# Will this change to a Trainium2 kernel pass its check?

The kernel runs 3 model parts in a row (wan, longf, mobilellm) on the 8 cores of one Trainium2 chip. It is written with Tile and Bass and kept as a source tree under src/, which a build step joins into one file. The check builds it, runs it in the instruction-level simulator with the race detector on, and compares the outputs with a reference. The source before the change passes.

## The change

~~~diff
--- a/src/schedule.py
+++ b/src/schedule.py
@@ -14,7 +14,7 @@
 from src.wan import weights as w_weights
 from src.wan.tokens import own, rows_of
 FIRST, LAST = w_plan.STAGES[0], m_plan.STAGES[-1]
-GROUPS_OF_LOADS = ("load_a", "load_c0", "load_x0", "load_x1", "load_x2", "load_b", "load_c", "load_d", "load_e", "load_f", "load_g", "load_h", "load_i", "load_j", "load_k", "load_l")
+GROUPS_OF_LOADS = ("load_a", "load_c0", *(f"load_x{i}" for i in range(4)), "load_b", "load_c", "load_d", "load_e", "load_f", "load_g", "load_h", "load_i", "load_j", "load_k", "load_l")
 def begin(kit):
     sync, act = (kit.nc.sync, kit.pid_sp), (kit.nc.scalar, kit.pid_act)
     with section(kit, "loads") as s:
@@ -23,6 +23,9 @@
         s.prefetch(1, kit.nc.scalar)
         s.prefetch(1, kit.nc.sync)
         norm.load(kit, s, 1, act, sync)
+        norm.load(kit, s, 2, act, sync)
+        mod.load_vectors(kit, s, kit.nc.sync)
+        consts.load_halves(kit, s, kit.nc.sync)
 def late_loads(kit):
     with section(kit, "late loads") as s:
         s.load("load_e", kit.sb["x_own"], own(kit.sb["x_own"], kit.ins["wan_x"], kit.pid_sp))
@@ -39,8 +42,8 @@
         w_bias.load_late(kit, s, kit.nc.sync)
     w_attention.run(kit)
     late_loads(kit)
-    mod.gates(kit)
     cross.run(kit)
+    mod.spread(kit)
     cross_output.run(kit)
     with section(kit, "longf loads") as s:
         w_bias.load_down(kit, s)
--- a/src/wan/memkv.py
+++ b/src/wan/memkv.py
@@ -2,7 +2,7 @@
 from src.wan import config as C
 from src.wan.bias import bias_row
 def feature_major(kit):
-    return kit.sb["x_half0"][:, 0, :].rearrange("p (k f) -> p k f", f=128)
+    return kit.sb["x_tile0"][:].rearrange("p (k f) -> p k f", f=128)
 def project(kit, s, name, psum):
     mem_t = feature_major(kit)
     bias_row(kit, psum, f"b_{name}")
@@ -25,7 +25,7 @@
         s.act.did(nc.scalar.activation(feature_major(kit)[:, 4 * q:4 * q + 4, :], kit.bank16(4 + q)[:, 0:512].rearrange("p (a b) -> p a b", a=4), ACT.Copy))
         s.touch(s.act, 4 + q)
     s.finish(s.pe, sb["mem"], sb["ident"])
-    s.finish(s.act, sb["x_half0"])
+    s.finish(s.act, sb["x_tile0"])
 def keys(kit, s, psum):
     nc, sb = kit.nc, kit.sb
     project(kit, s, "ck", psum)
--- a/src/wan/mod.py
+++ b/src/wan/mod.py
@@ -87,28 +87,37 @@
             s.finish(s.dve, sb["mod_b"], sb["mod_b_row"])
             s.finish(s.pe, sb["cond"], sb["ident_f"])
 def sums(kit, s):
-    nc, sb, psum = kit.nc, kit.sb, kit.bank(0)[:, 0:48]
+    nc, sb, psum, dve = kit.nc, kit.sb, kit.bank(0)[:, 0:48], s.dve
     for i in range(2):
         add_up(kit, s, sb["mod_b_rows"][:, i, :], psum[:, 24 * i:24 * i + 24])
-    s.dve.after(s.pe)
+    dve.after(s.pe)
     order = lambda x, names: x.rearrange(f"p ({names} b) -> p t i b", t=2, i=2)
-    n = s.dve.did(nc.vector.tensor_tensor(
+    dve.did(nc.vector.tensor_tensor(
         out=order(sb["mod"][:, 24:72], "t i"), in0=order(psum, "i t"), in1=order(sb["vecs"][:, 24:72], "t i"), op=ALU.add))
+    dve.after(dve)
+    n = dve.did(nc.vector.tensor_copy(sb["gate_cols"][:], sb["mod"][:, 24:36]))
+    dve.did(nc.vector.tensor_scalar(out=sb["mod"][:, 48:60], in0=sb["mod"][:, 48:60], scalar1=1.0, scalar2=None, op0=ALU.add))
     s.finish(s.pe, sb["halves"], sb["mod_b_rows"])
+    s.finish(dve, sb["mod"], sb["vecs"])
     return n
-def gates(kit):
+def gates(kit, s, ready):
+    nc, sb, (pe, act) = kit.nc, kit.sb, (s.pe, s.act)
+    pe.after(s.dve, ready)
+    for b in range(12):
+        out = kit.bank(b // 4)[:, b % 4 * 128:b % 4 * 128 + 128]
+        last = nc.tensor.matmul(out, lhsT=sb["gate_cols"][:, b:b + 1].to_broadcast([128, 128]), rhs=sb["ident"][:], start=True, stop=True)
+    act.after(pe, pe.did(last))
+    for c in range(3):
+        act.did(nc.scalar.activation(sb["gate2"][:, c * 512:c * 512 + 512], kit.bank(c), ACT.Copy))
+    n, rows = act.n, kit.bank(3)[0:12, 0:128]
+    act.after(pe, pe.did(nc.tensor.transpose(rows, sb["mod"][:, 60:72], sb["ident_f"][:])))
+    act.did(nc.scalar.activation(sb["gate_rows"][:], rows, ACT.Copy))
+    s.finish(act, sb["gate_rows"], sb["gate2"])
+    s.finish(pe, sb["mod"], sb["gate_cols"], sb["ident_f"])
+    return n
+def spread(kit):
     nc, sb = kit.nc, kit.sb
-    with section(kit, "wan gates") as s:
-        pe, dve, psum = s.pe, s.dve, kit.bank(1)[0:12, 0:256]
-        pe.after(dve, sums(kit, s))
-        for a, at in enumerate((24, 60)):
-            last = nc.tensor.transpose(psum[:, 128 * a:128 * a + 128], sb["mod"][:, at:at + 12], sb["ident_f"][:])
-        s.finish(dve, sb["gate_rows"], kit.ps[0], n=empty_rows(kit, dve, sb["gate_rows"][:], psum, (pe, pe.did(last))))
-        dve.did(nc.vector.tensor_scalar(out=sb["mod"][:, 48:60], in0=sb["mod"][:, 48:60], scalar1=1.0, scalar2=None, op0=ALU.add))
-        s.finish(dve, sb["mod"], sb["vecs"])
-        s.finish(pe, sb["mod"], sb["ident_f"])
-    line = nc.dram_tensor("wan_gates", [2, C.D], BF)
-    nc.sync.dma_start(out=line[:, :].rearrange("a (b f) -> b a f", f=128), in_=sb["gate_rows"][:])
-    for a, name in enumerate(("gate2", "gate5")):
-        nc.sync.dma_start(out=sb[name][:], in_=line[a, :].partition_broadcast(128))
+    line = nc.dram_tensor("wan_gate", [1, C.D], BF)
+    nc.sync.dma_start(out=line[0, :].rearrange("(b f) -> b f", f=128), in_=sb["gate_rows"][:])
+    nc.sync.dma_start(out=sb["gate5"][:], in_=line[0, :].partition_broadcast(128))
 
--- a/src/wan/norm.py
+++ b/src/wan/norm.py
@@ -5,20 +5,19 @@
 from src.common.warm import warm
 from src.wan import bias, config as C, mod
 from src.wan.tokens import half
-def load(kit, s, i, *queues, count=1):
-    x = kit.sb[f"x_half{i // 2}"]
+def load(kit, s, i, *queues):
+    x = kit.sb[f"x_tile{i}"]
     for j, (engine, pid) in enumerate(queues):
-        parts = half(x[:, i % 2:i % 2 + count, :], kit.ins["wan_x"], pid % 2, i, count)
-        s.load(f"load_x{i}", x, parts[j::len(queues)], engine)
+        s.load(f"load_x{i}", x, half(x[:].unsqueeze(1), kit.ins["wan_x"], pid % 2, i, 1)[j::len(queues)], engine)
 def load_rope(kit, s, engine, pid):
     for name in ("cos", "sin"):
         s.load("load_d", kit.sb[name], half(kit.sb[name], kit.ins[f"wan_{name}"], pid % 2, 0, 4), engine)
 def tile(kit, i):
-    return kit.sb[f"x_half{i // 2}"][:, i % 2, :]
+    return kit.sb[f"x_tile{i}"][:]
 class Measure:
     def __init__(self, kit, s):
         self.kit, self.s, self.roots = kit, s, {}
-        self.st = [kit.sb[f"ln_stat{i // 2}"][:, 21 * (i % 2):21 * (i % 2) + 21] for i in range(C.TILES)]
+        self.st = [kit.sb[f"ln_stat{i}"][:] for i in range(C.TILES)]
     def look(self, i):
         for c in range(3):
             stats(self.s, tile(self.kit, i), self.st[i], c, 3)
@@ -39,22 +38,20 @@
             nc.scalar.preload_act_table_set(EXP_SET)
             rows = mod.first(kit, s)
             s.sp.after(s.act, rows)
-            load(kit, s, 2, (nc.sync, kit.pid_sp), (nc.scalar, kit.pid_act), count=2)
-            mod.load_vectors(kit, s, nc.sync)
-            consts.load_halves(kit, s, nc.sync)
+            load(kit, s, 3, (nc.sync, kit.pid_sp), (nc.scalar, kit.pid_act))
             bias.load(kit, s)
             s.prefetch(2)
             for i in range(2):
                 x.root(i, x.look(i))
                 x.divide(i)
-            s.arrived(s.pe, "load_a")
             mod.vectors(kit, s)
             bias.load_gains(kit, s)
             load_rope(kit, s, nc.sync, kit.pid_sp)
             s.load("load_b", sb["mem"], [(sb["mem"][:], kit.ins["wan_mem"][:, :])])
             consts.load_pick(kit, s, nc.sync, kit.pid_sp)
-            s.finish(s.dve, sb["ln_stat0"], sb["x_half0"])
-            s.finish(s.act, sb["ln_stat0"], sb["eps6"])
+            stats = [sb[f"ln_stat{i}"] for i in range(2)]
+            s.finish(s.dve, *stats, *(sb[f"x_tile{i}"] for i in range(2)))
+            s.finish(s.act, *stats, sb["eps6"])
 class Turned:
     def __init__(self, kit, s):
         self.kit, self.s, self.turned, self.emptied, self.free = kit, s, {}, {}, {}
@@ -93,9 +90,10 @@
         self.s.pe.after(*self.emptied[b, k])
     def finish(self):
         s, sb = self.s, self.kit.sb
-        s.finish(s.pe, sb["x_half0"], sb["x_half1"], sb["ident"], sb["ident_f"], sb["halves"], sb["mod_a_rows"], sb["heat"])
-        s.finish(s.dve, sb["mod"], sb["h_t0"], sb["h_t1"], sb["x_half1"], sb["ln_stat1"])
-        s.finish(s.act, sb["mod"], sb["h_t0"], sb["h_t1"], sb["ln_stat1"], sb["eps6"])
+        stats = [sb[f"ln_stat{i}"] for i in (2, 3)]
+        s.finish(s.pe, *(sb[f"x_tile{i}"] for i in range(C.TILES)), sb["ident"], sb["ident_f"], sb["halves"], sb["mod_a_rows"], sb["heat"])
+        s.finish(s.dve, sb["mod"], sb["h_t0"], sb["h_t1"], *(sb[f"x_tile{i}"] for i in (2, 3)), *stats)
+        s.finish(s.act, sb["mod"], sb["h_t0"], sb["h_t1"], *stats, sb["eps6"])
 def rope_tables(kit, s):
     nc, sb = kit.nc, kit.sb
     for a in range(2):
--- a/src/wan/output.py
+++ b/src/wan/output.py
@@ -1,5 +1,5 @@
 from src.common.base import ACT, ALU
-from src.wan import config as C
+from src.wan import config as C, mod
 from src.wan.wide import Wide, blocks, cut, turn
 ORDER = [3 * g + h for h in range(3) for g in range(4)]
 PARTS = ((5, 0, 512), (6, 512, 512), (7, 1024, 256), (4, 1280, 256))
@@ -8,11 +8,16 @@
     return kit.sb[f"mix_all{k % 3}"][:, 2 * (k // 3):2 * (k // 3) + 2, :]
 def run(kit, s, queries):
     nc, sb, (pe, dve, act) = kit.nc, kit.sb, (s.pe, s.dve, s.act)
+    summed = mod.sums(kit, s)
+    w = Wide(kit, s, "o", PARTS, ORDER, lambda k: block(kit, k))
+    w.bias()
+    w.all(0, 2)
+    gated = mod.gates(kit, s, summed)
+    left = act.n
     s.claim(dve, sb["x1"], sb["x1_b"], sb["q2"], *(sb[f"q2_t{c}"] for c in range(3)))
     s.claim(act, *(sb[f"x1_t{c}"] for c in range(3)), sb["cq"], sb["p2"], sb["p2_t"])
-    w = Wide(kit, s, "o", PARTS, ORDER, lambda k: block(kit, k))
-    w.bias()
-    w.all(0, 8)
+    w.all(2, 8)
+    dve.after(act, gated)
     ends = [w.end(i, 8) for i in range(len(PARTS))]
     w.drop(hold=True)
     s.refill(pe, ends[0])
@@ -33,6 +38,7 @@
             act.after(pe, n)
             turned[c] = act.did(nc.scalar.activation(sb[f"x1_t{c}"][:], blocks(p), ACT.Copy))
             s.touch(act, TURNS[c])
+    pe.after(act, left)
     turned_part(0, 0, 4, 0, True)
     queries.bias()
     turned_part(1, 4, 4, 1, True)
--- a/src/wan/plan.py
+++ b/src/wan/plan.py
@@ -6,7 +6,7 @@
     ("vec_rows", [93, 128], BF, "w_mod", "w_ln"), ("vecs", [128, 93], F32, "w_mod", "w_up"),
     ("mod_a", [128, 12], F32, "w_mod", "w_ln"), ("mod_a_row", [12, 1, 128], F32, "w_mod", "w_q"), ("mod_a_rows", [96, 1, 128], F32, "w_mod", "w_q"),
     ("mod_b", [128, 24], F32, "w_attn", "w_attn"), ("mod_b_row", [12, 2, 128], F32, "w_attn", "w_mix"), ("mod_b_rows", [96, 2, 128], F32, "w_attn", "w_o"),
-    ("gate_rows", [12, 2, 128], BF, "w_o", "w_cross"),
+    ("gate_rows", [12, 128], BF, "w_o", "w_co"), ("gate_cols", [128, 12], BF, "w_o", "w_o"),
     ("mod", [128, 72], F32, "w_mod", "w_co"),
     ("mem", [128, D], BF, "w_mod", "w_q"), 
     ("mk", [128, G], BF, "w_qkv", "w_qkv"), ("memkv", [128, 6, 128], BF, "w_qkv", "w_o"),
@@ -14,7 +14,7 @@
     ("brow", [128, D], BF, "w_attn", "w_cq"), ("brow_g", [128, 768], BF, "w_mod", "w_qkv"),
     ("g_q", [128, G], BF, "w_mod", "w_qkv"), ("g_k", [128, G], BF, "w_mod", "w_qkv"), ("g_ck", [128, G], BF, "w_mod", "w_qkv"),
     ("g_cq", [128, D], BF, "w_attn", "w_cq"),
-    ("x_half0", [128, 2, D], BF, "w_mod", "w_qkv"), ("x_half1", [128, 2, D], BF, "w_mod", "w_q"), *((f"ln_stat{j}", [128, 42], F32, "w_mod", "w_q") for j in range(2)), *((f"h_t{b}", [128, KT, 256], BF, "w_q", "w_qkv") for b in range(2)),
+    *((f"x_tile{i}", [128, D], BF, "w_mod", "w_q" if i else "w_qkv") for i in range(TILES)), *((f"ln_stat{i}", [128, 21], F32, "w_mod", "w_q") for i in range(TILES)), *((f"h_t{b}", [128, KT, 256], BF, "w_q", "w_qkv") for b in range(2)),
     ("cos", [128, TILES, 64], BF, "w_mod", "w_q"), ("sin", [128, TILES, 64], BF, "w_mod", "w_q"),
     ("cos2", [128, TILES, 64, 2], BF, "w_q", "w_qkv"), ("sin2", [128, TILES, 64, 2], BF, "w_q", "w_qkv"),
     ("raw", [128, 2, G], BF, "w_q", "w_qkv"), ("rope_a", [128, 2, G], BF, "w_q", "w_qkv"), ("rope_b", [128, 2, G], BF, "w_q", "w_qkv"),
@@ -28,7 +28,7 @@
     ("prob_wide", [128, 3, 1024], BF, "w_attn", "w_attn"), ("prob_t_wide", [128, 3, 1024], BF, "w_attn", "w_attn"),
     ("diag", [128, 3, 2, 128], BF, "w_attn", "m_attn"), ("att_stat", [128, 24], F32, "w_attn", "m_attn"),
     *((f"mix{h}", [128, 8, 64], BF, "w_attn", "w_mix") for h in range(3)), *((f"mix_all{h}", [128, 8, 64], BF, "w_attn", "w_o") for h in range(3)),
-    ("x_own", [128, D], BF, "w_attn", "w_o"), ("gate2", [128, D], BF, "w_attn", "w_o"), ("gate5", [128, D], BF, "w_attn", "l_o"),
+    ("x_own", [128, D], BF, "w_attn", "w_o"), ("gate2", [128, D], BF, "w_o", "w_o"), ("gate5", [128, D], BF, "w_co", "l_o"),
     ("x1", [128, D], F32, "w_o", "w_up"), ("b_co", [128, D], BF, "w_attn", "w_o"), ("b_down", [128, D], BF, "w_up", "w_up"), ("x1_b", [128, D], BF, "w_o", "w_o"), *((f"x1_t{c}", [128, 4, 128], BF, "w_o", "w_cq") for c in range(3)),
     ("q2", [128, D], BF, "w_o", "w_cq"), *((f"q2_t{c}", [128, 4, 128], BF, "w_o", "w_cross") for c in range(3)), ("cq", [128, 4], F32, "w_o", "w_cross"),
     ("p2", [128, H, 256], BF, "w_o", "w_cross"), ("p2_t", [128, 2 * H, 128], BF, "w_o", "w_cross"),
--- a/src/wan/qkv.py
+++ b/src/wan/qkv.py
@@ -61,15 +61,16 @@
             pe, act, dve = s.pe, s.act, s.dve
             tables = norm.rope_tables(kit, s)
             s.claim(s.pool, sb["sum_k_row"])
-            ready, seen = tiles.begin(), x.look(2)
+            x.root(2, x.look(2))
+            ready, seen = tiles.begin(), x.look(3)
             act.after(act, ready)
             for k in range(BY_ACT):
                 tiles.modulate(0, k, act)
-            x.root(2, seen)
+                if k == 2:
+                    x.root(3, seen)
             dve.after(act, ready)
             for k in range(BY_ACT, C.KT):
                 tiles.modulate(0, k, dve)
-            x.root(3, x.look(3))
             for i in (2, 3):
                 x.divide(i)
             divided = dve.n
@@ -127,7 +128,7 @@
             rotated_all(kit, s, "g_q")
             s.finish(act, sb["v_own"], sb["rstd"], sb["eps6"])
             s.finish(dve, sb["rstd"], sb["diag_k"], sb["ident"])
-            s.finish(pe, sb["x_half0"], sb["sum_k_rows"], sb["pick_k"], kit.ps[3])
+            s.finish(pe, sb["x_tile0"], sb["sum_k_rows"], sb["pick_k"], kit.ps[3])
 def diagonal(kit, s, out, column):
     return s.dve.did(kit.nc.vector.tensor_scalar(out=out, in0=kit.sb["ident"][:], scalar1=column, scalar2=None, op0=ALU.mult))
 def feature_major(kit, s, which, name, banks, diag, ready=(), free=()):
@@ -183,5 +184,5 @@
             s.touch(act, 7)
             s.finish(act, sb["memkv"], sb["eps6"], rstd)
             s.finish(dve, sb["diag_q"], sb["diag_m"], rstd)
-            s.finish(pe, sb["h_t0"], sb["h_t1"], sb["ones_sq"], sb["brow_g"], sb["x_half0"], sb["rot"], sb["sum_rows"], sb["pick"], sb["ident"], sb["mk"], sb["diag_k"], sb["diag_q"], sb["diag_m"], *kit.ps)
+            s.finish(pe, sb["h_t0"], sb["h_t1"], sb["ones_sq"], sb["brow_g"], sb["x_tile0"], sb["rot"], sb["sum_rows"], sb["pick"], sb["ident"], sb["mk"], sb["diag_k"], sb["diag_q"], sb["diag_m"], *kit.ps)
 
~~~

## Review

The diff moves the gate work from its own section into run of src/wan/output.py, with new semaphore counts and banks 0 to 3. What do the lines around that hunk order on PE, DVE and Activation, and which banks does the later code use?

~~~text
$ cat -n src/wan/output.py | sed -n '1,75p'
1	from src.common.base import ACT, ALU
2	from src.wan import config as C
3	from src.wan.wide import Wide, blocks, cut, turn
4	ORDER = [3 * g + h for h in range(3) for g in range(4)]
5	PARTS = ((5, 0, 512), (6, 512, 512), (7, 1024, 256), (4, 1280, 256))
6	TURNS = (3, 5, 6)
7	def block(kit, k):
8	    return kit.sb[f"mix_all{k % 3}"][:, 2 * (k // 3):2 * (k // 3) + 2, :]
9	def run(kit, s, queries):
10	    nc, sb, (pe, dve, act) = kit.nc, kit.sb, (s.pe, s.dve, s.act)
11	    s.claim(dve, sb["x1"], sb["x1_b"], sb["q2"], *(sb[f"q2_t{c}"] for c in range(3)))
12	    s.claim(act, *(sb[f"x1_t{c}"] for c in range(3)), sb["cq"], sb["p2"], sb["p2_t"])
13	    w = Wide(kit, s, "o", PARTS, ORDER, lambda k: block(kit, k))
14	    w.bias()
15	    w.all(0, 8)
16	    ends = [w.end(i, 8) for i in range(len(PARTS))]
17	    w.drop(hold=True)
18	    s.refill(pe, ends[0])
19	    ready = []
20	    for i, end in enumerate(ends):
21	        cols = w.columns(i)
22	        dve.after(pe, end)
23	        dve.did(nc.vector.tensor_tensor(out=sb["x1"][:, cols], in0=w.psum(i), in1=sb["gate2"][:, cols], op=ALU.mult))
24	        s.touch(dve, PARTS[i][0])
25	        dve.after(dve)
26	        ready.append(dve.did(nc.vector.tensor_tensor(out=sb["x1_b"][:, cols], in0=sb["x1"][:, cols], in1=sb["x_own"][:, cols], op=ALU.add)))
27	    turned = {}
28	    def turned_part(c, k, count, part, last):
29	        p = kit.bank16(TURNS[c])
30	        pe.after(dve, ready[part])
31	        n = turn(kit, s, k, sb["x1_b"], p[:, 128 * (k % 4):], count)
32	        if last:
33	            act.after(pe, n)
34	            turned[c] = act.did(nc.scalar.activation(sb[f"x1_t{c}"][:], blocks(p), ACT.Copy))
35	            s.touch(act, TURNS[c])
36	    turned_part(0, 0, 4, 0, True)
37	    queries.bias()
38	    turned_part(1, 4, 4, 1, True)
39	    pe.after(act, turned[0])
40	    queries.all(0, 2)
41	    turned_part(2, 8, 2, 2, False)
42	    turned_part(2, 10, 2, 3, True)
43	    dve.after(dve)
44	    for c in range(3):
45	        dve.did(nc.vector.tensor_tensor(out=sb["x1"][:, cut(c)], in0=sb["x1"][:, cut(c)], in1=sb["x_own"][:, cut(c)], op=ALU.add))
46	    dve.after(dve)
47	    for c in range(3):
48	        dve.did(nc.vector.tensor_tensor(out=sb["x1"][:, cut(c)], in0=sb["x1"][:, cut(c)], in1=sb["b_co"][:, cut(c)], op=ALU.add))
49	    s.finish(dve, sb["x1"], sb["x_own"], sb["gate2"], sb["b_co"])
50	    s.finish(pe, *(sb[f"mix_all{h}"] for h in range(3)), sb["x1_b"])
51	    s.finish(act, *(sb[f"x1_t{c}"] for c in range(3)))
52	    return turned
~~~

Lines 6 and 28 to 42 show that the turns use banks 3, 5 and 6 through PE, and line 23 reads gate2 on DVE; the claims of lines 11 and 12 stand before the output sums of line 15. From the diff's did and after, called on lines such as s.dve, and its s.finish, s.claim and s.touch: where in src are these defined?

~~~text
$ grep -rnE 'def (did|after|finish|claim|touch|refill|section|load|arrived|prefetch|bank|bank16|tile|release|hand|root|look|divide|add_up|empty_rows|half)\b|^class ' src
src/wan/down.py:34:class Own:
src/wan/down.py:59:    def finish(self):
src/wan/tokens.py:3:def half(dst, src, t, first, count):
src/wan/norm.py:8:def load(kit, s, i, *queues, count=1):
src/wan/norm.py:16:def tile(kit, i):
src/wan/norm.py:18:class Measure:
src/wan/norm.py:22:    def look(self, i):
src/wan/norm.py:27:    def root(self, i, seen):
src/wan/norm.py:30:    def divide(self, i):
src/wan/norm.py:58:class Turned:
src/wan/norm.py:70:    def bank(self, b, k):
src/wan/norm.py:94:    def finish(self):
src/wan/bias.py:3:def load(kit, s):
src/wan/cross.py:6:class Cross:
src/wan/mod.py:30:def empty_rows(kit, line, rows, psum, n):
src/wan/mod.py:32:def add_up(kit, s, rows, psum):
src/wan/mod.py:71:class Second:
src/wan/wide.py:3:class Wide:
src/wan/up.py:19:        def half(m, t):
src/mobilellm/project.py:4:class Tiles:
src/mobilellm/project.py:87:    def finish(self):
src/mobilellm/enter.py:6:def load(kit, s, engine):
src/mobilellm/hidden.py:6:class Hidden:
src/common/base.py:17:class Kit:
src/common/base.py:21:    def bank(self, b):
src/common/base.py:25:    def bank16(self, b):
src/common/arena.py:38:class Arena:
src/common/lines.py:2:class Line:
src/common/lines.py:5:    def did(self, inst, by=1):
src/common/lines.py:9:    def after(self, line, n=None):
src/common/lines.py:11:class Section:
src/common/lines.py:17:    def finish(self, line, *tensors, n=None):
src/common/lines.py:19:    def claim(self, line, *tensors):
src/common/lines.py:21:    def touch(self, line, *banks):
src/common/lines.py:24:    def load(self, group, tensor, parts, engine=None, reads=()):
src/common/lines.py:32:    def arrived(self, line, group):
src/common/lines.py:46:    def release(self, name):
src/common/lines.py:48:    def refill(self, line=None, n=None, upto=None, pace=None):
src/common/lines.py:59:    def prefetch(self, count, engine=None):
src/common/lines.py:83:def section(kit, name):
(55 lines in all)
~~~

The listing places the line, section, claim, touch, finish and load definitions in src/common/lines.py. What exactly does each of them order, and how do a claim, a group of loads and a touch bind to slots?

~~~text
$ cat -n src/common/lines.py | sed -n '1,80p'
1	from contextlib import contextmanager
2	class Line:
3	    def __init__(self, engine, sem):
4	        self.engine, self.sem, self.n = engine, sem, 0
5	    def did(self, inst, by=1):
6	        inst.then_inc(self.sem, by)
7	        self.n += by
8	        return self.n
9	    def after(self, line, n=None):
10	        self.engine.wait_ge(line.sem, line.n if n is None else n)
11	class Section:
12	    def __init__(self, kit):
13	        nc, sem = kit.nc, kit.sems
14	        self.kit, self.done, self.loaded, self.read, self.groups, self.touched, self.recent = kit, {}, {}, {}, {}, {}, []
15	        self.pe, self.dve, self.act = Line(nc.tensor, sem["pe"]), Line(nc.vector, sem["dve"]), Line(nc.scalar, sem["act"])
16	        self.pool, self.sp = Line(nc.gpsimd, sem["pool"]), Line(nc.sync, sem["sp"])
17	    def finish(self, line, *tensors, n=None):
18	        self.done.setdefault((line.sem, line.n if n is None else n), []).extend(t[:] for t in tensors)
19	    def claim(self, line, *tensors):
20	        line.engine.clobber_nop([line.engine.lower_ap(t[:]) for t in tensors])
21	    def touch(self, line, *banks):
22	        for bank in banks:
23	            self.touched[line.sem, bank // 2] = line.n
24	    def load(self, group, tensor, parts, engine=None, reads=()):
25	        engine = engine or self.kit.nc.sync
26	        sem = self.kit.sems[group]
27	        entry = self.groups.setdefault(group, [sem, 0, []])
28	        for dst, src in parts:
29	            engine.dma_start(out=dst, in_=src).then_inc(sem, 16)
30	            entry[1] += 16
31	        entry[2] += [tensor, *reads]
32	    def arrived(self, line, group):
33	        line.engine.wait_ge(*self.groups[group][:2])
34	    def weights(self, name, line=None):
35	        stream = self.kit.stream
36	        slot = stream.slot(name)
37	        if slot in self.loaded:
38	            (line or self.pe).engine.wait_ge(stream.sems[slot], self.loaded[slot])
39	        return stream.get(name)
40	    def drop(self, name, line=None, n=None, hold=False):
41	        stream, line = self.kit.stream, line or self.pe
42	        self.read[stream.slot(name)] = (line, line.n if n is None else n)
43	        stream.release(name)
44	        if not hold:
45	            self.refill()
46	    def release(self, name):
47	        self.kit.stream.release(name)
48	    def refill(self, line=None, n=None, upto=None, pace=None):
49	        stream = self.kit.stream
50	        if line:
51	            self.sp.after(line, n)
52	        while (slot := stream.free(upto)) is not None:
53	            if slot in self.read:
54	                self.sp.after(*self.read[slot])
55	            if pace and len(self.recent) >= pace:
56	                self.sp.engine.wait_ge(*self.recent[-pace])
57	            self.loaded[slot] = stream.issue(self.loaded.get(slot, 0))
58	            self.recent.append((stream.sems[slot], self.loaded[slot]))
59	    def prefetch(self, count, engine=None):
60	        stream = self.kit.stream
61	        for _ in range(count):
62	            slot = stream.free(None)
63	            self.loaded[slot] = stream.issue(engine=engine)
64	    def keep(self, *names, line=None):
65	        stream, line = self.kit.stream, line or self.pe
66	        for name in names:
67	            self.read[stream.slot(name)] = (line, line.n)
68	    def close(self):
69	        stream = self.kit.stream
70	        for slot, (line, n) in self.read.items():
71	            if slot not in self.loaded:
72	                self.finish(line, stream.slots[slot], n=n)
73	        for (sem, pair), n in self.touched.items():
74	            self.done.setdefault((sem, n), []).append(self.kit.ps[pair][:])
75	        for line in (self.pe, self.dve, self.act, self.pool, self.sp):
76	            if line.n:
77	                self.done.setdefault((line.sem, line.n), [])
78	        for sem, n, tensors in self.groups.values():
79	            self.done.setdefault((sem, n), []).extend(t[:] for t in tensors)
80	        for slot, n in self.loaded.items():
~~~

The same listing places Kit, bank and bank16 in src/common/base.py; the diff writes kit.bank(0) to kit.bank(3) from the output section. How are banks and sb tensors obtained and what do they bind to?

~~~text
$ cat -n src/common/base.py | sed -n '1,75p'
1	from concourse import bass, mybir
2	BF, F32, U8 = mybir.dt.bfloat16, mybir.dt.float32, mybir.dt.uint8
3	ALU, ACT, AX = mybir.AluOpType, mybir.ActivationFunctionType, mybir.AxisListType
4	PE, DVE, SCALAR, POOL, SP = (
5	    mybir.EngineType.PE, mybir.EngineType.DVE, mybir.EngineType.Activation, mybir.EngineType.Pool, mybir.EngineType.SP,
6	)
7	CORES = 8
8	GROUPS = [list(range(CORES))]
9	EXP_SET, RSQRT_SET = "natural_log_exp_and_others", "abs_reciprocal_sqrt_and_small"
10	HEADS_FROM = 2
11	SIZE = {BF: 2, F32: 4, U8: 1}
12	def nbytes(shape, dtype):
13	    n = SIZE[dtype]
14	    for d in shape[1:]:
15	        n *= d
16	    return n
17	class Kit:
18	    def __init__(self, tc, ins, outs):
19	        self.tc, self.nc, self.ins, self.outs = tc, tc.nc, ins, outs
20	        self.sb, self.stream, self.turn, self.collected = None, None, 0, 0
21	    def bank(self, b):
22	        return self.ps[b // 2][:, (b % 2) * 512:(b % 2) * 512 + 512]
23	    def pair(self, p):
24	        return self.ps[p][:, :]
25	    def bank16(self, b):
26	        return self.bank(b).bitcast(BF)
27	def head_group(pid):
28	    return (pid + 6 - HEADS_FROM) % 6
29	def ds(start, size):
30	    return bass.ds(start, size)
~~~

The same listing places empty_rows and add_up in src/wan/mod.py, both used in the functions that the diff rewrites. Which lines, tiles and waits do they use, and where does the old gate work get its inputs?

~~~text
$ cat -n src/wan/mod.py | sed -n '1,80p'
1	from src.common.base import ACT, ALU, BF
2	from src.common.exchange import gather
3	from src.common.lines import section
4	from src.wan import config as C
5	def load_cond(kit, s, engine):
6	    s.load("load_l", kit.sb["cond_row"], [(kit.sb["cond_row"][:], kit.ins["wan_cond"][:, :])], engine)
7	def load_vectors(kit, s, engine):
8	    sb, ins = kit.sb, kit.ins
9	    rows, blocks = sb["vec_rows"], lambda x: x.rearrange("(a b) -> a b", b=128)
10	    s.load("load_a", rows, [
11	        (rows[0:72, :], blocks(ins["wan_b_mod"][:])), (rows[72:89, :], blocks(ins["wan_b_up"][0:2176])),
12	        (rows[89:90, :], blocks(ins["wan_b_up"][2112:2240])), (rows[90:93, :], blocks(ins["wan_b_v"][:])),
13	    ], engine)
14	def partial(kit, s, names, per, blocks, psum, last_of_all=True):
15	    views = [s.weights(n) for n in names]
16	    for b in blocks:
17	        for k in range(3):
18	            w = views[k // per][:, k % per, b * 128:b * 128 + 128]
19	            last = kit.nc.tensor.matmul(psum[:, b:b + 1], lhsT=w, rhs=kit.sb["cond"][:, k:k + 1], start=k == 0, stop=k == 2)
20	    s.pe.did(last)
21	    for n in names if last_of_all else ():
22	        s.drop(n, hold=True)
23	def empty_cols(kit, line, cols, psum, n):
24	    line.after(*n)
25	    return line.did(line.engine.tensor_copy(cols, psum) if line.engine is kit.nc.vector else line.engine.activation(cols, psum, ACT.Copy))
26	def turn_cols(kit, s, cols, psum):
27	    for i in range(cols.shape[1] // 12):
28	        last = kit.nc.tensor.transpose(psum[:, 128 * i:128 * i + 128], cols[:, 12 * i:12 * i + 12], kit.sb["ident_f"][:])
29	    return s.pe.did(last)
30	def empty_rows(kit, line, rows, psum, n):
31	    return empty_cols(kit, line, rows, psum.rearrange("p (a f) -> p a f", a=rows.shape[1]), n)
32	def add_up(kit, s, rows, psum):
33	    return s.pe.did(kit.nc.tensor.matmul(psum, lhsT=rows, rhs=kit.sb["halves"][:], start=True, stop=True))
34	def condition(kit, s):
35	    nc, sb, (pe, act), cond = kit.nc, kit.sb, (s.pe, s.act), kit.bank(7)[:, 0:3]
36	    for k in range(3):
37	        last = nc.tensor.matmul(cond[:, k:k + 1], lhsT=sb["cond_row"][0:1, k * 128:k * 128 + 128], rhs=sb["ones_sq"][0:1, 0:1], start=True, stop=True)
38	    act.after(pe, pe.did(last))
39	    act.did(nc.scalar.activation(sb["cond"][:], cond, ACT.Silu))
40	    s.finish(act, kit.ps[3])
41	    s.finish(pe, sb["cond_row"], sb["ones_sq"])
42	def vectors(kit, s):
43	    nc, sb, vecs = kit.nc, kit.sb, kit.bank16(6)[:, 0:93]
44	    s.dve.after(s.pe, s.pe.did(nc.tensor.transpose(vecs, sb["vec_rows"][:, :], sb["ident"][0:93, 0:93])))
45	    s.dve.did(nc.vector.tensor_copy(sb["vecs"][:], vecs))
46	    s.dve.after(s.dve)
47	    s.dve.did(nc.vector.tensor_scalar(out=sb["vecs"][:, 12:24], in0=sb["vecs"][:, 12:24], scalar1=1.0, scalar2=None, op0=ALU.add))
48	    s.finish(s.dve, sb["vecs"], kit.ps[3])
49	    s.finish(s.pe, sb["vec_rows"], sb["ident"])
50	def first(kit, s):
51	    sb, (pe, act) = kit.sb, (s.pe, s.act)
52	    cols, rows = kit.bank(5)[:, 0:12], kit.bank(4)[0:12, 0:128]
53	    pe.after(act, 1)
54	    partial(kit, s, ["w_mod_a0", "w_mod_a1"], 2, range(12), cols)
55	    pe.after(act, empty_cols(kit, act, sb["mod_a"][:], cols, (pe, pe.n)))
56	    n = empty_rows(kit, act, sb["mod_a_row"][:], rows, (pe, turn_cols(kit, s, sb["mod_a"][:], rows)))
57	    s.finish(act, sb["mod_a"], sb["mod_a_row"], kit.ps[2])
58	    s.finish(pe, sb["cond"], sb["ident_f"])
59	    return n
60	def rows(kit, name):
61	    flat = lambda x: x[:].rearrange("p a f -> p (a f)")
62	    return flat(kit.sb[f"{name}_rows"]), flat(kit.sb[f"{name}_row"])
63	def spread_first(kit):
64	    return gather(kit, [rows(kit, "mod_a")], "R p f -> S (R p) f")
65	def apply_first(kit, s, psum):
66	    nc, sb = kit.nc, kit.sb
67	    nc.tensor.matmul(psum, lhsT=sb["mod_a_rows"][:, 0, :], rhs=sb["halves"][:], start=True, stop=False)
68	    s.act.after(s.pe, s.pe.did(nc.tensor.matmul(psum, lhsT=sb["ident_f"][:], rhs=sb["vecs"][:, 0:24], start=False, stop=True)))
69	    s.finish(s.pe, sb["vecs"])
70	    return s.act.did(nc.scalar.activation(sb["mod"][:, 0:24], psum, ACT.Copy))
71	class Second:
72	    def __init__(self, kit, s):
73	        self.kit, self.s, self.freed = kit, s, {}
74	        self.cols, self.rows = kit.bank(6)[:, 0:24], kit.bank(7)[0:12, 0:256]
75	    def step(self, n, place):
76	        kit, sb, s = self.kit, self.kit.sb, self.s
77	        if (n, place) == (0, "last"):
78	            partial(kit, s, ["w_mod_b0", "w_mod_b1", "w_mod_b2"], 1, range(24), self.cols)
79	            self.summed = s.pe.n
80	        if (n, place) == (1, "middle"):
~~~

Lines 17 to 31 of src/common/lines.py show finish, touch and load keyed on semaphore counts, while claim issues a clobber_nop without a count, and base.py lines 21 to 26 map banks 0 and 1 to pair 0, 2 and 3 to pair 1. Lines 44 to 48 of mod.py need vec_rows before the PE transpose, and the diff drops that wait. What does the section's close and entry in src/common/lines.py wait for?

~~~text
$ cat -n src/common/lines.py | sed -n '76,130p'
76	            if line.n:
77	                self.done.setdefault((line.sem, line.n), [])
78	        for sem, n, tensors in self.groups.values():
79	            self.done.setdefault((sem, n), []).extend(t[:] for t in tensors)
80	        for slot, n in self.loaded.items():
81	            self.done.setdefault((stream.sems[slot], n), []).append(stream.slots[slot][:])
82	@contextmanager
83	def section(kit, name):
84	    s = Section(kit)
85	    with kit.tc.tile_critical(name=name, done=s.done):
86	        yield s
87	        s.close()
~~~

Mod.py lines 32 and 33 show add_up as one PE matmul reading halves. Hazard candidates now are: vec_rows and halves before their load, banks 0 to 3 under the gates, gate2 written before read. From the diff's Wide, bias and all: what do these PE instructions read and write and when is their count taken?

~~~text
$ cat -n src/wan/wide.py | sed -n '1,60p'
1	from src.wan import config as C
2	from src.wan.bias import bias_row
3	class Wide:
4	    def __init__(self, kit, s, name, parts, order, lhs, opened=False):
5	        self.kit, self.s, self.name, self.parts, self.order, self.lhs, self.opened, self.views = kit, s, name, parts, order, lhs, opened, {}
6	    def psum(self, i):
7	        return self.kit.bank(self.parts[i][0])[:, 0:self.parts[i][2]]
8	    def columns(self, i):
9	        return slice(self.parts[i][1], self.parts[i][1] + self.parts[i][2])
10	    def bias(self):
11	        for i, (_, first, n) in enumerate(self.parts):
12	            bias_row(self.kit, self.psum(i), f"b_{self.name}", first, n)
13	        self.opened = True
14	    def step(self, i, j):
15	        if j // 2 not in self.views:
16	            self.views[j // 2] = self.s.weights(f"w_{self.name}{j // 2}")
17	        w = self.views[j // 2][:, j % 2, self.columns(i)]
18	        return self.kit.nc.tensor.matmul(self.psum(i), lhsT=self.lhs(self.order[j]), rhs=w, start=j == 0 and not self.opened, stop=j == C.KT - 1)
19	    def all(self, lo, hi):
20	        for j in range(lo, hi):
21	            for i in range(len(self.parts)):
22	                self.step(i, j)
23	    def end(self, i, first):
24	        for j in range(first, C.KT):
25	            last = self.step(i, j)
26	        return self.s.pe.did(last)
27	    def drop(self, hold=False, first=0):
28	        for i in range(first, C.KT // 2):
29	            self.s.drop(f"w_{self.name}{i}", hold=hold)
30	def turn(kit, s, k, src, psum, count=4):
31	    for j in range(count):
32	        last = kit.nc.tensor.transpose(psum[:, j * 128:(j + 1) * 128], src[:, (k + j) * 128:(k + j + 1) * 128], kit.sb["ident"][:])
33	    return s.pe.did(last)
34	def cut(c, n=512):
35	    return slice(c * n, (c + 1) * n)
36	def blocks(psum, n=4):
37	    return psum[:, 0:128 * n].rearrange("p (a b) -> p a b", a=n)
~~~

The diff also moves gates out of src/schedule.py, adds loads there, and places spread after cross.run. Which sections enclose output.run and the new loads, and what runs before them?

~~~text
$ cat -n src/schedule.py | sed -n '1,75p'
1	from contextlib import ExitStack
2	from src import landing
3	from src.common import consts
4	from src.common.arena import Arena
5	from src.common.base import BF, POOL, SP, Kit
6	from src.common.exchange import collect, on_rank0
7	from src.common.lines import section
8	from src.common.stream import Stream
9	from src.longf import attend as l_attend, down as l_down, enter as l_enter, output as l_output, plan as l_plan, up as l_up
10	from src.longf import weights as l_weights
11	from src.mobilellm import attend as m_attend, down as m_down, enter as m_enter, output as m_output, plan as m_plan
12	from src.mobilellm import up as m_up, weights as m_weights
13	from src.wan import attention as w_attention, bias as w_bias, cross, cross_output, down, mod, norm, plan as w_plan, qkv, up
14	from src.wan import weights as w_weights
15	from src.wan.tokens import own, rows_of
16	FIRST, LAST = w_plan.STAGES[0], m_plan.STAGES[-1]
17	GROUPS_OF_LOADS = ("load_a", "load_c0", "load_x0", "load_x1", "load_x2", "load_b", "load_c", "load_d", "load_e", "load_f", "load_g", "load_h", "load_i", "load_j", "load_k", "load_l")
18	def begin(kit):
19	    sync, act = (kit.nc.sync, kit.pid_sp), (kit.nc.scalar, kit.pid_act)
20	    with section(kit, "loads") as s:
21	        norm.load(kit, s, 0, act, sync)
22	        mod.load_cond(kit, s, kit.nc.sync)
23	        s.prefetch(1, kit.nc.scalar)
24	        s.prefetch(1, kit.nc.sync)
25	        norm.load(kit, s, 1, act, sync)
26	def late_loads(kit):
27	    with section(kit, "late loads") as s:
28	        s.load("load_e", kit.sb["x_own"], own(kit.sb["x_own"], kit.ins["wan_x"], kit.pid_sp))
29	        w_bias.load_gain(kit, s)
30	def wan_layer(kit, y0):
31	    nc = kit.nc
32	    consts.build(kit)
33	    begin(kit)
34	    norm.measure(kit)
35	    qkv.keys(kit)
36	    qkv.queries(kit)
37	    qkv.values(kit)
38	    with section(kit, "wan bias") as s:
39	        w_bias.load_late(kit, s, kit.nc.sync)
40	    w_attention.run(kit)
41	    late_loads(kit)
42	    mod.gates(kit)
43	    cross.run(kit)
44	    cross_output.run(kit)
45	    with section(kit, "longf loads") as s:
46	        w_bias.load_down(kit, s)
47	        l_enter.load(kit, s, nc.sync)
48	        m_enter.load(kit, s, nc.sync)
49	    up.run(kit)
50	    down.send(kit, 0)
51	    m_enter.load_weights(kit)
52	    l_enter.vectors(kit)
53	    l_enter.row_sums(kit)
54	    l_enter.hand_over(kit, [y0[:, 0:768]], lambda r: [(0, rows_of(y0[:, 0:768], kit.sb["y0_lo"], r))])
55	    m_enter.fold_attention(kit)
56	    down.send(kit, 1)
57	def longf_layer(kit, y0):
58	    l_attend.run(kit)
59	    with m_enter.spread(kit, [y0[:, 768:1536]], lambda r: [(0, rows_of(y0[:, 768:1536], kit.sb["y0_hi"], r))]):
60	        with section(kit, "longf rows") as s:
61	            ready, taken = l_output.run(kit, s)
62	            m_enter.tables(kit, s)
63	            hidden = l_up.run(kit, s, ready, taken)
64	            l_down.run(kit, s, hidden)
65	def mobilellm_layer(kit, y0):
66	    y1 = kit.nc.dram_tensor("y1_whole", list(kit.outs[1].shape), BF)
67	    with collect(kit, [y1[:, :]], lambda r: [(0, l_down.rows_of(kit, y1, r))]):
68	        pass
69	    m_enter.residual(kit)
70	    m_attend.run(kit)
71	    store_whole(kit, 0, y0, range(0, 1024, 512))
72	    m_output.run(kit)
73	    m_up.run(kit)
74	    store_whole(kit, 1, y1, range(0, 640, 320))
75	    m_down.run(kit)
~~~

Close in src/common/lines.py hands counts to Tile, and each Section starts a load group at 0, so moving loads between sections can leave a group split over two. From load_vectors and load_halves in the diff: which group names does each load, arrival, stage and user of halves in src name?

~~~text
$ grep -rnE '"load_|arrived\(|"halves"|"gate_rows"|"gate5"|"ident_f"' src
src/wan/down.py:52:        dve.did(nc.vector.tensor_tensor(out=sb["x2g"][:], in0=self.banks[c], in1=sb["gate5"][:, cut], op=ALU.mult))
src/wan/down.py:61:        self.s.finish(self.s.dve, sb["x2g"], self.y0, sb["x2"], sb["gate5"])
src/wan/norm.py:12:        s.load(f"load_x{i}", x, parts[j::len(queues)], engine)
src/wan/norm.py:15:        s.load("load_d", kit.sb[name], half(kit.sb[name], kit.ins[f"wan_{name}"], pid % 2, 0, 4), engine)
src/wan/norm.py:50:            s.arrived(s.pe, "load_a")
src/wan/norm.py:54:            s.load("load_b", sb["mem"], [(sb["mem"][:], kit.ins["wan_mem"][:, :])])
src/wan/norm.py:96:        s.finish(s.pe, sb["x_half0"], sb["x_half1"], sb["ident"], sb["ident_f"], sb["halves"], sb["mod_a_rows"], sb["heat"])
src/wan/bias.py:5:    s.load("load_k", sb["brow_g"], [(sb["brow_g"][row:row + 1, col:col + 384], ins[f"wan_{name}"][:].unsqueeze(0)) for name, (row, col) in GROUPED.items()])
src/wan/bias.py:8:        s.load("load_c", kit.sb[name], [(kit.sb[name][:], kit.ins[f"wan_{src}"][:].partition_broadcast(128))])
src/wan/bias.py:11:    s.load("load_e", sb["brow"], [(sb["brow"][32 * i:32 * i + 1, :], ins[f"wan_{name}"][:].unsqueeze(0)) for i, name in enumerate(WIDE)], engine)
src/wan/bias.py:14:        s.load("load_i", kit.sb[name], [(kit.sb[name][:], kit.ins[f"wan_{src}"][:].partition_broadcast(128))])
src/wan/bias.py:16:    s.load("load_f", kit.sb["b_down"], [(kit.sb["b_down"][:], kit.ins["wan_b_down"][:].partition_broadcast(128))])
src/wan/plan.py:9:    ("gate_rows", [12, 2, 128], BF, "w_o", "w_cross"),
src/wan/plan.py:31:    ("x_own", [128, D], BF, "w_attn", "w_o"), ("gate2", [128, D], BF, "w_attn", "w_o"), ("gate5", [128, D], BF, "w_attn", "l_o"),
src/wan/mod.py:6:    s.load("load_l", kit.sb["cond_row"], [(kit.sb["cond_row"][:], kit.ins["wan_cond"][:, :])], engine)
src/wan/mod.py:10:    s.load("load_a", rows, [
src/wan/mod.py:28:        last = kit.nc.tensor.transpose(psum[:, 128 * i:128 * i + 128], cols[:, 12 * i:12 * i + 12], kit.sb["ident_f"][:])
src/wan/mod.py:33:    return s.pe.did(kit.nc.tensor.matmul(psum, lhsT=rows, rhs=kit.sb["halves"][:], start=True, stop=True))
src/wan/mod.py:58:    s.finish(pe, sb["cond"], sb["ident_f"])
src/wan/mod.py:67:    nc.tensor.matmul(psum, lhsT=sb["mod_a_rows"][:, 0, :], rhs=sb["halves"][:], start=True, stop=False)
src/wan/mod.py:68:    s.act.after(s.pe, s.pe.did(nc.tensor.matmul(psum, lhsT=sb["ident_f"][:], rhs=sb["vecs"][:, 0:24], start=False, stop=True)))
src/wan/mod.py:88:            s.finish(s.pe, sb["cond"], sb["ident_f"])
src/wan/mod.py:97:    s.finish(s.pe, sb["halves"], sb["mod_b_rows"])
src/wan/mod.py:105:            last = nc.tensor.transpose(psum[:, 128 * a:128 * a + 128], sb["mod"][:, at:at + 12], sb["ident_f"][:])
src/wan/mod.py:106:        s.finish(dve, sb["gate_rows"], kit.ps[0], n=empty_rows(kit, dve, sb["gate_rows"][:], psum, (pe, pe.did(last))))
src/wan/mod.py:109:        s.finish(pe, sb["mod"], sb["ident_f"])
src/wan/mod.py:111:    nc.sync.dma_start(out=line[:, :].rearrange("a (b f) -> b a f", f=128), in_=sb["gate_rows"][:])
src/wan/mod.py:112:    for a, name in enumerate(("gate2", "gate5")):
src/wan/up.py:28:            s.dve.did(nc.vector.tensor_tensor(out=sb["x1"][:, cut(c)], in0=sb["b_down"][:, cut(c)], in1=sb["gate5"][:, cut(c)], op=ALU.mult))
src/wan/up.py:32:        s.finish(s.dve, sb["x1"], sb["x2"], sb["gate5"], sb["b_down"])
src/wan/qkv.py:52:    s.act.after(s.pe, s.pe.did(nc.tensor.transpose(psum[0:n, 0:128], sb["ssq"][:, first:first + n], sb["ident_f"][:])))
src/wan/qkv.py:55:    s.finish(s.pe, sb["ssq"], sb["ident_f"])
src/mobilellm/output.py:51:            s.finish(pe, sb["m_mix_a_all"], sb["m_mix_b_all"], sb["m_yo"], sb["m_x1"], sb["m_sq"], sb["m_xg"], sb["ident"], sb["ident_f"], sb["ones_sq"], *kit.ps)
src/mobilellm/project.py:23:            last = kit.nc.tensor.matmul(p[64 * b:64 * b + 64, :], lhsT=kit.sb["m_r_all"][:], rhs=kit.sb["ident_f"][0:8, b:8:2], start=True, stop=True)
src/mobilellm/project.py:91:        s.finish(s.pe, sb["m_r_all"], sb["ident_f"], sb["m_xt"], sb["m_wqkv"], sb["m_rot"])
src/mobilellm/enter.py:8:        s.load("load_h", kit.sb[f"m_{name}"], [(kit.sb[f"m_{name}"][:], kit.ins[f"mobilellm_{name}"][:, :].rearrange("(i p) d -> p i d", p=128))], engine)
src/mobilellm/enter.py:26:            s.load("load_j", sb["m_yo"], parts, reads=[sb["m_yt"]])
src/mobilellm/enter.py:29:        s.load("load_g", kit.sb["m_w"], list(projections(kit, kit.sb["m_w"])))
src/mobilellm/hidden.py:38:                last = self.kit.nc.tensor.matmul(out, lhsT=sb["m_x1"][:, first + j, :], rhs=sb["ident_f"][:], start=j == 0, stop=False, skip_group_check=True)
src/schedule.py:17:GROUPS_OF_LOADS = ("load_a", "load_c0", "load_x0", "load_x1", "load_x2", "load_b", "load_c", "load_d", "load_e", "load_f", "load_g", "load_h", "load_i", "load_j", "load_k", "load_l")
(50 lines in all)
~~~

Schedule.py lines 42 to 44 put gates before cross.run, while output.run takes queries, and src/wan/cross.py has class Cross. Which banks does its code use, which section calls output.run, and what does PE or Activation do ahead of it?

~~~text
$ cat -n src/wan/cross.py | sed -n '1,70p'
1	from src.common.base import ACT, ALU, AX
2	from src.common.lines import section
3	from src.common.warm import warm
4	from src.wan import config as C, output, query
5	from src.wan.wide import Wide, blocks
6	class Cross:
7	    def __init__(self, kit, s):
8	        self.kit, self.s, self.topped = kit, s, []
9	        self.exped, self.emptied, self.mixed, self.turned = {}, {}, {}, {}
10	    def pair(self, g):
11	        return self.kit.pair((2, 3, 0)[g])
12	    def scores(self, g):
13	        pe, sb, p = self.s.pe, self.kit.sb, self.pair(g)
14	        for j in range(4):
15	            h = 4 * g + j
16	            keys = sb["memkv_all"][:, 2 * (h // 3):2 * (h // 3) + 2, h % 3, :]
17	            last = pe.engine.matmul(p[:, j * 256:(j + 1) * 256], lhsT=sb[f"q2_t{g}"][:, j, :], rhs=keys, start=True, stop=True)
18	        return pe.did(last)
19	    def top(self, g, scored, lo=0, hi=4):
20	        dve = self.s.dve
21	        dve.after(self.s.pe, scored)
22	        heads = self.pair(g).rearrange("p (a b) -> p a b", a=4)[:, lo:hi, :]
23	        dve.did(dve.engine.tensor_reduce(out=self.kit.sb["stat"][:, 4 * g + lo:4 * g + hi], in_=heads, axis=AX.X, op=ALU.max, negate=True))
24	        self.s.touch(dve, (4, 6, 0)[g])
25	    def scale(self, g, lo=0, hi=4):
26	        top = self.kit.sb["stat"][:, 4 * g + lo:4 * g + hi]
27	        return self.s.dve.did(self.s.dve.engine.tensor_scalar(out=top, in0=top, scalar1=self.kit.sb["cq"][:, 3:4], scalar2=None, op0=ALU.mult))
28	    def exp(self, g, *topped):
29	        act, sb = self.s.act, self.kit.sb
30	        st, p = sb["stat"], self.pair(g)
31	        for j in range(4):
32	            if j * len(topped) % 4 == 0:
33	                act.after(self.s.dve, topped[j * len(topped) // 4])
34	            h = 4 * g + j
35	            self.exped[g] = act.did(act.engine.activation(
36	                sb["p2"][:, h, :], p[:, j * 256:(j + 1) * 256], ACT.Exp, scale=sb["cq"][:, 3:4], bias=st[:, h:h + 1], accum_out=st[:, 12 + h:13 + h]))
37	        self.s.touch(act, (4, 6, 0)[g])
38	    def diagonals(self, g):
39	        dve, sb = self.s.dve, self.kit.sb
40	        inverse = sb["stat"][:, 24 + 4 * g:28 + 4 * g]
41	        dve.after(self.s.act, self.exped[g])
42	        dve.did(dve.engine.reciprocal(out=inverse, in_=sb["stat"][:, 12 + 4 * g:16 + 4 * g]))
43	        dve.after(dve)
44	        if g >= 1:
45	            dve.after(self.s.pe, self.turned[g - 1])
46	        for j in range(4):
47	            n = dve.did(dve.engine.tensor_scalar(out=sb["diag4"][:, j, :], in0=sb["ident"][:], scalar1=inverse[:, j:j + 1], scalar2=None, op0=ALU.mult))
48	        return n
49	    def turn(self, g, ready):
50	        pe, act, dve, sb = self.s.pe, self.s.act, self.s.dve, self.kit.sb
51	        pe.after(dve, ready)
52	        if g >= 1:
53	            pe.after(act, self.emptied[g - 1][0])
54	            pe.after(dve, self.emptied[g - 1][1])
55	        t, out = self.kit.pair(1), sb["p2_t"][:, 8 * g:8 * g + 8, :]
56	        for b in range(8):
57	            last = pe.engine.matmul(t[:, b * 128:(b + 1) * 128], lhsT=sb["p2"][:, 4 * g + b // 2, b % 2 * 128:b % 2 * 128 + 128], rhs=sb["diag4"][:, b // 2, :], start=True, stop=True)
58	            if b == 3:
59	                first = pe.did(last)
60	        self.turned[g] = pe.did(last)
61	        act.after(pe, first)
62	        a = act.did(act.engine.activation(out[:, 0:4, :], blocks(t[:, 0:512]), ACT.Copy))
63	        dve.after(pe, self.turned[g])
64	        self.s.touch(act, 2)
65	        self.emptied[g] = (a, dve.did(dve.engine.tensor_copy(out[:, 4:8, :], blocks(t[:, 512:1024]))))
66	        self.s.touch(dve, 2)
67	    def values(self, g):
68	        pe, dve, sb = self.s.pe, self.s.dve, self.kit.sb
69	        o = self.kit.bank((4, 6, 5)[g])
70	        pe.after(self.s.act, self.exped[min(g, 1)])
~~~

The first 40 of 50 matches showed load_a in mod.py line 10, norm.py line 50 and schedule.py line 17, and no group for halves, which remains open. Cross.py line 11 maps scores to pairs 2, 3 and 0, so later writes can meet the gate banks. Which instructions, warm-ups and counts surround output.run, and does anything enter banks 0 to 3 first?

~~~text
$ cat -n src/wan/cross.py | sed -n '71,135p'
71	        pe.after(self.s.act, self.emptied[g][0])
72	        for j in range(4):
73	            h = 4 * g + j
74	            if j == 2:
75	                pe.after(dve, self.emptied[g][1])
76	            for t in range(2):
77	                last = pe.engine.matmul(o[:, j * 128:(j + 1) * 128], lhsT=sb["memkv_all"][:, 2 * (h // 3) + t, 3 + h % 3, :], rhs=sb["p2_t"][:, 2 * h + t, :], start=t == 0, stop=t == 1)
78	        dve.after(pe, pe.did(last))
79	        self.mixed[g] = dve.did(dve.engine.tensor_copy(sb[f"cmix{g}"][:], blocks(o)))
80	        self.s.touch(dve, (4, 6, 5)[g])
81	        self.s.finish(dve, sb[f"cmix{g}"])
82	def run(kit):
83	    sb = kit.sb
84	    with section(kit, "wan output and cross-attention") as s:
85	        x, w = Cross(kit, s), query.sums(kit, s)
86	        scored = query.project(kit, s, x, w, output.run(kit, s, w))
87	        co = sums(kit, s)
88	        warm(kit, s, 2, 6)
89	        x.exp(0, *x.topped[:2])
90	        ready = x.diagonals(0)
91	        x.top(2, scored)
92	        s.dve.after(s.dve)
93	        x.topped.append(x.scale(2))
94	        x.exp(1, x.topped[2])
95	        x.turn(0, ready)
96	        warm(kit, s, 5, 4)
97	        x.exp(2, x.topped[3])
98	        ready = x.diagonals(1)
99	        x.values(0)
100	        x.turn(1, ready)
101	        s.pe.after(s.dve, x.mixed[0])
102	        s.pe.after(s.act, x.exped[1])
103	        for j in range(3):
104	            co.step(0, j)
105	        ready = x.diagonals(2)
106	        x.values(1)
107	        s.pe.after(s.act, x.exped[2])
108	        co.step(0, 3)
109	        co.step(1, 0)
110	        co.step(2, 0)
111	        x.turn(2, ready)
112	        co.step(1, 1)
113	        co.step(2, 1)
114	        x.values(2)
115	        s.keep("w_co0", "w_co1")
116	        s.finish(s.dve, sb["stat"], sb["diag4"], sb["cq"])
117	        s.finish(s.act, sb["p2"], sb["p2_t"])
118	        s.finish(s.pe, sb["memkv_all"], sb["p2"], sb["p2_t"], sb["heat"], *(sb[f"q2_t{c}"] for c in range(3)), *(sb[f"cmix{c}"] for c in range(3)), *kit.ps)
119	        s.finish(s.dve, sb["p2_t"], sb["ident"], *(sb[f"q2_t{c}"] for c in range(3)))
120	CO = ((7, 0, 512), (0, 512, 512), (1, 1024, 256), (6, 1280, 256))
121	BEGUN = (4, 2, 2, 0)
122	def sums(kit, s, opened=False):
123	    return Wide(kit, s, "co", CO, list(range(C.KT)), lambda k: kit.sb[f"cmix{k // 4}"][:, k % 4, :], opened)
~~~

The group of load_halves stayed open, as the earlier listing stopped at 40 lines, and so did the waits with fixed counts, which its pattern did not search for. From load_halves in the diff, which group does it use, which waits take literal numbers, and which banks does the query part write?

~~~text
$ grep -rnE 'load_c0|"load_c"|def load_halves|s\.load\(.*halves|arrived\(|\.after\([a-z.]+, [0-9]+\)|PARTS =|Wide\(kit|def warm|("|'"'"')halves("|'"'"')|("ident|"ones_sq).*\[' src
src/wan/down.py:26:            s.act.after(s.pe, 1)
src/wan/down.py:45:        self.added[c] = self.s.pe.did(self.kit.nc.tensor.matmul(self.banks[c], lhsT=self.kit.sb["ident"][:], rhs=other, start=False, stop=True))
src/wan/down.py:62:        self.s.finish(self.s.pe, sb["hid"], sb["ident"], sb[f"part{self.half}_oth"])
src/wan/tokens.py:2:PARTS = ((0, 32, 512, 1024), (32, 8, 384, 512), (40, 24, 0, 384))
src/wan/norm.py:50:            s.arrived(s.pe, "load_a")
src/wan/norm.py:80:            last = kit.nc.tensor.transpose(self.psum(b, k)[:, a * 128:(a + 1) * 128], tile(kit, 2 * b + a)[:, k * 128:(k + 1) * 128], kit.sb["ident"][:])
src/wan/norm.py:96:        s.finish(s.pe, sb["x_half0"], sb["x_half1"], sb["ident"], sb["ident_f"], sb["halves"], sb["mod_a_rows"], sb["heat"])
src/wan/bias.py:8:        s.load("load_c", kit.sb[name], [(kit.sb[name][:], kit.ins[f"wan_{src}"][:].partition_broadcast(128))])
src/wan/bias.py:24:    kit.nc.tensor.matmul(psum, lhsT=kit.sb["ones_sq"][row:row + 1, :], rhs=rhs, start=True, stop=False)
src/wan/query.py:7:    return Wide(kit, s, "cq", [(c, 512 * c, 512) for c in range(3)], list(range(C.KT)), lambda k: kit.sb[f"x1_t{k // 4}"][:, k % 4, :])
src/wan/query.py:56:    s.finish(pe, *(sb[f"x1_t{c}"] for c in range(3)), sb["brow"], sb["ones_sq"], sb["q2"])
src/wan/cross.py:47:            n = dve.did(dve.engine.tensor_scalar(out=sb["diag4"][:, j, :], in0=sb["ident"][:], scalar1=inverse[:, j:j + 1], scalar2=None, op0=ALU.mult))
src/wan/cross.py:119:        s.finish(s.dve, sb["p2_t"], sb["ident"], *(sb[f"q2_t{c}"] for c in range(3)))
src/wan/cross.py:123:    return Wide(kit, s, "co", CO, list(range(C.KT)), lambda k: kit.sb[f"cmix{k // 4}"][:, k % 4, :], opened)
src/wan/output.py:5:PARTS = ((5, 0, 512), (6, 512, 512), (7, 1024, 256), (4, 1280, 256))
src/wan/output.py:13:    w = Wide(kit, s, "o", PARTS, ORDER, lambda k: block(kit, k))
src/wan/cross_output.py:52:                line.after(pe, pe.did(nc.tensor.transpose(p, sb["x2_h"][:, k * 128:(k + 1) * 128], sb["ident"][:])))
src/wan/cross_output.py:63:            s.finish(pe, *(sb[f"cmix{c}"] for c in range(3)), sb["x2_h"], sb["ident"], sb["heat"], *kit.ps)
src/wan/mod.py:28:        last = kit.nc.tensor.transpose(psum[:, 128 * i:128 * i + 128], cols[:, 12 * i:12 * i + 12], kit.sb["ident_f"][:])
src/wan/mod.py:33:    return s.pe.did(kit.nc.tensor.matmul(psum, lhsT=rows, rhs=kit.sb["halves"][:], start=True, stop=True))
src/wan/mod.py:37:        last = nc.tensor.matmul(cond[:, k:k + 1], lhsT=sb["cond_row"][0:1, k * 128:k * 128 + 128], rhs=sb["ones_sq"][0:1, 0:1], start=True, stop=True)
src/wan/mod.py:44:    s.dve.after(s.pe, s.pe.did(nc.tensor.transpose(vecs, sb["vec_rows"][:, :], sb["ident"][0:93, 0:93])))
src/wan/mod.py:53:    pe.after(act, 1)
src/wan/mod.py:67:    nc.tensor.matmul(psum, lhsT=sb["mod_a_rows"][:, 0, :], rhs=sb["halves"][:], start=True, stop=False)
src/wan/mod.py:68:    s.act.after(s.pe, s.pe.did(nc.tensor.matmul(psum, lhsT=sb["ident_f"][:], rhs=sb["vecs"][:, 0:24], start=False, stop=True)))
src/wan/mod.py:97:    s.finish(s.pe, sb["halves"], sb["mod_b_rows"])
src/wan/mod.py:105:            last = nc.tensor.transpose(psum[:, 128 * a:128 * a + 128], sb["mod"][:, at:at + 12], sb["ident_f"][:])
src/wan/wide.py:32:        last = kit.nc.tensor.transpose(psum[:, j * 128:(j + 1) * 128], src[:, (k + j) * 128:(k + j + 1) * 128], kit.sb["ident"][:])
src/wan/memkv.py:20:            last = nc.tensor.transpose(kit.bank16(4 + q)[:, j * 128:(j + 1) * 128], sb["mem"][:, k * 128:(k + 1) * 128], sb["ident"][:])
src/wan/qkv.py:46:    s.finish(s.pe, sb["h_t0"], sb["h_t1"], sb["ones_sq"], sb["brow_g"])
src/wan/qkv.py:52:    s.act.after(s.pe, s.pe.did(nc.tensor.transpose(psum[0:n, 0:128], sb["ssq"][:, first:first + n], sb["ident_f"][:])))
src/wan/qkv.py:132:    return s.dve.did(kit.nc.vector.tensor_scalar(out=out, in0=kit.sb["ident"][:], scalar1=column, scalar2=None, op0=ALU.mult))
src/wan/qkv.py:186:            s.finish(pe, sb["h_t0"], sb["h_t1"], sb["ones_sq"], sb["brow_g"], sb["x_half0"], sb["rot"], sb["sum_rows"], sb["pick"], sb["ident"], sb["mk"], sb["diag_k"], sb["diag_q"], sb["diag_m"], *kit.ps)
src/mobilellm/output.py:23:                nc.tensor.matmul(psum(kit, j), lhsT=sb["ident"][:], rhs=sb["m_yo"][:, j, :], start=True, stop=False)
src/mobilellm/output.py:51:            s.finish(pe, sb["m_mix_a_all"], sb["m_mix_b_all"], sb["m_yo"], sb["m_x1"], sb["m_sq"], sb["m_xg"], sb["ident"], sb["ident_f"], sb["ones_sq"], *kit.ps)
src/mobilellm/project.py:23:            last = kit.nc.tensor.matmul(p[64 * b:64 * b + 64, :], lhsT=kit.sb["m_r_all"][:], rhs=kit.sb["ident_f"][0:8, b:8:2], start=True, stop=True)
src/mobilellm/project.py:57:            last = kit.nc.tensor.transpose(p[:, 128 * j:128 * j + 128], flat[:, 128 * j:128 * j + 128], kit.sb["ident"][:])
src/mobilellm/project.py:91:        s.finish(s.pe, sb["m_r_all"], sb["ident_f"], sb["m_xt"], sb["m_wqkv"], sb["m_rot"])
src/mobilellm/hidden.py:31:            last = self.kit.nc.tensor.matmul(self.kit.bank(4)[:, 0:128], lhsT=self.kit.sb["ones_sq"][:], rhs=self.squared(k), start=k == 0, stop=k == C.KT - 1)
src/mobilellm/hidden.py:38:                last = self.kit.nc.tensor.matmul(out, lhsT=sb["m_x1"][:, first + j, :], rhs=sb["ident_f"][:], start=j == 0, stop=False, skip_group_check=True)
(61 lines in all)
~~~

Query.py line 7 puts the query sums in banks 0 to 2 and cross.py line 85 only constructs them before output.run, so nothing at that place writes those banks first. The literal wait at mod.py line 53 lies in code the diff keeps. The group of load_halves, its wait and the arena placement of the new tiles were not shown and stay open.

## Verdict

1. The change splits x_half and ln_stat per tile, loads earlier, and moves the gate sums into output.run; gate2 now comes from PE broadcasts in banks 0 to 2, gate_rows from bank 3.
2. Before, a separate section and DMAs through DRAM ordered this.
3. Bank 0: the sums are read by DVE, then pe.after(s.dve, ready) holds the gate matmuls until after that read and the gate_cols copy. The DVE add touches mod columns 48 to 59, the PE transpose reads 60 to 71.
4. gate2: dve.after(act, gated) precedes the multiply of output.py line 23; gated counts the three copies.
5. The heaviest risk: Activation may still be reading a gate bank when output.py line 31 turns x1_b into bank 3 and queries.bias (output.py line 37) opens banks 0 to 2. pe.after(act, left), set before turned_part(0) and queries.bias, includes the gate_rows copy, so it comes out ordered. PARTS uses banks 4 to 7, so the early w.all(0, 2) shares no bank with the gates.
6. gate5 is filled by spread after the section; the first readers shown are in down.py and up.py, later.
7. vec_rows lost arrived(load_a), but lines.py line 79 hands the group of the earlier section to Tile, which likely makes PE wait.
8. Open: the load group of halves, arena offsets of the new tiles, and qkv.py's root order. These are likely harmless.

Forecast: passes.

## The check

~~~text
tile_stack_wan_longf_mobilellm.py: 49 modules, 2720 lines
Relative error of output 0 in the simulator: 2.555e-03
Relative error of output 1 in the simulator: 5.175e-03
Relative error of output 2 in the simulator: 6.220e-03
1 passed
~~~

## What the pass rests on

The check passed, with relative errors up to 6.220e-03. The wait of greatest weight is pe.after(act, left) before turned_part(0) in src/wan/output.py, since ready[0] reaches PE through gated alone, which is taken before the gate_rows copy. Without that wait, is the gate_rows read of bank 3 still ordered with the transposes there?

The wait pe.after(act, left) makes PE wait for the Activation copy of bank 3 into gate_rows before turned_part(0) transposes x1_b into the same bank through bank16(3). The other path, from Activation through dve.after(act, gated) and ready[0] to PE, carries a count taken before that copy and so covers the three gate2 copies but not gate_rows. Without the wait, the write of PE and the read of Activation in bank 3 have no order, and the race detector should report them.

~~~diff
--- a/src/wan/output.py
+++ b/src/wan/output.py
@@ -38,7 +38,6 @@
             act.after(pe, n)
             turned[c] = act.did(nc.scalar.activation(sb[f"x1_t{c}"][:], blocks(p), ACT.Copy))
             s.touch(act, TURNS[c])
-    pe.after(act, left)
     turned_part(0, 0, 4, 0, True)
     queries.bias()
     turned_part(1, 4, 4, 1, True)
~~~

PsumBankConflict: the race detector names the PE transpose of turn, src/wan/wide.py line 32, and the Activation read of bank 3 for gate_rows in src/wan/mod.py, both on the PSUM tensor of pair 1.

~~~text
tile_stack_wan_longf_mobilellm.py: 49 modules, 2719 lines
E   concourse.bass_interp.WorkerRaceCondition: Worker process crashed during simulation: 1 (exit code 1), 2 (exit code 1), 3 (exit code 1), 4 (exit code 1), 5 (exit code 1), 6 (exit code 1), 7 (exit code 1), 8 (exit code 1)
E   Worker 1 raised bass_rust.PsumBankConflict: PSUM bank conflict (core 0): PE WRITE(ps1) and the earlier Activation READ(ps1) both use PSUM bank 3, partitions 0-31, and nothing orders them: the earlier instruction is Activation instruction #92 and engine PE is only synchronized with Activation instructions through #91. Two engines may not access one 2048-byte PSUM bank within the same 32-partition quadrant at the same time, reads included and whether or not their bytes overlap (here partitions 0-11 on Activation and 0-127 on PE): the bank is one single-ported RAM per partition and the hardware does not arbitrate. On trn2 the NEFF runs to completion and NRT reports TRAINIUM_NC_ERROR_TYPE_PSUM_COLLISION (NRT_EXEC_COMPLETED_WITH_ERR, code 1004), a colliding read can return corrupted data and a colliding Activation or DVE write is mostly dropped; measured for every pairing of a PE write, an Activation read or write and a DVE read or write in one block, clean across quadrants and across banks. Order the two with a semaphore wait, or put them on different banks. (neuron-cc's scheduler fe
E   Prior Instruction I-2364 : ACT Activation wait:S[pe]>=125 out=[dt.bfloat16@timed_kernel/gate_rows_280_set:[[128, 12], [1, 128]]] in=[dt.float32@ps1_set+512:[[1024, 12], [1, 128]], 0, 1, 0] func=ActivationFunctionType.Copy  update:S[act]++1 layer=timed_kernel
E   Current Instruction I-2446 :  PE Matmult wait:S[dve]>=156 out=[dt.bfloat16@ps1_set+1024:[[2048, 128], [1, 128]]] in=[dt.bfloat16@timed_kernel/ident_142_set:[[128, 128], [1, 128]], dt.bfloat16@timed_kernel/x1_b_235_set:[[1536, 128], [1, 128]]] start_tensor_calc=True stop_tensor_calc=True is_transpose=True tile_size=(128, 128) tile_position=(0, 0)  layer=timed_kernel
E   Prior READ AP: PhysicalAccessPattern(ap=[[1024, 12], [1, 128]], offset=512, dtype=dt.float32, dynamic_ap_info=None, memref='ps1', memsetref='ps1_set', shape_register=None, bass_ap=None)
E   Current WRITE AP: PhysicalAccessPattern(ap=[[2048, 128], [1, 128]], offset=1024, dtype=dt.bfloat16, dynamic_ap_info=None, memref='ps1', memsetref='ps1_set', shape_register=None, bass_ap=None)
E   Prior Instruction Traceback:
E     File "test_sim_stack_wan_longf_mobilellm.py", line 1161, in test_tile_stack_wan_longf_mobilellm
E       _rtest()
E     File "test_sim_stack_wan_longf_mobilellm.py", line 867, in test_tile_stack_wan_longf_mobilellm
E       _ret = tile_stack_wan_longf_mobilellm_kernel(tc, ins, outs)
E     File "src/main.py:7, in tile_stack_wan_longf_mobilellm_kernel
E       schedule__run(tc, ins, outs)
E     File "src/schedule.py:97, in schedule__run
E       schedule__wan_layer(kit, y0)
E     File "src/schedule.py:45, in schedule__wan_layer
E       wan_cross__run(kit)
E     File "src/wan/cross.py:86, in wan_cross__run
E       scored = wan_query__project(kit, s, x, w, wan_output__run(kit, s, w))
E     File "src/wan/output.py:15, in wan_output__run
E       gated = wan_mod__gates(kit, s, summed)
E     File "src/wan/mod.py:114, in wan_mod__gates
E       act.did(nc.scalar.activation(sb["gate_rows"][:], rows, common_base__ACT.Copy))
E   Current Instruction Traceback:
E     File "test_sim_stack_wan_longf_mobilellm.py", line 1161, in test_tile_stack_wan_longf_mobilellm
E       _rtest()
E     File "test_sim_stack_wan_longf_mobilellm.py", line 867, in test_tile_stack_wan_longf_mobilellm
E       _ret = tile_stack_wan_longf_mobilellm_kernel(tc, ins, outs)
E     File "src/main.py:7, in tile_stack_wan_longf_mobilellm_kernel
E       schedule__run(tc, ins, outs)
E     File "src/schedule.py:97, in schedule__run
E       schedule__wan_layer(kit, y0)
E     File "src/schedule.py:45, in schedule__wan_layer
E       wan_cross__run(kit)
E     File "src/wan/cross.py:86, in wan_cross__run
E       scored = wan_query__project(kit, s, x, w, wan_output__run(kit, s, w))
E     File "src/wan/output.py:41, in wan_output__run
E       turned_part(0, 0, 4, 0, True)
E     File "src/wan/output.py:36, in turned_part
E       n = wan_wide__turn(kit, s, k, sb["x1_b"], p[:, 128 * (k % 4):], count)
E     File "src/wan/wide.py:32, in wan_wide__turn
E       last = kit.nc.tensor.transpose(psum[:, j * 128:(j + 1) * 128], src[:, (k + j) * 128:(k + j + 1) * 128], kit.sb["ident"][:])
E   (The other workers' errors are in this exception's `raised`, and on stderr.)
1 failed
~~~

## Why

In the changed src/wan/output.py, pe.after(act, left) makes PE wait for the Activation copy of bank 3 into gate_rows before turned_part(0) transposes x1_b into that bank. The other path, dve.after(act, gated) followed by ready[0], carries a count taken after the gate2 copies and before the gate_rows copy. With the wait removed, the check stopped with PsumBankConflict: the unordered read was Activation instruction #92, while PE was synchronized only through #91. With the wait, the check passed. The runs do not isolate the moved loads, the split tiles or the other gate waits.

In these two runs, the transpose into bank 3 held where PE waited for a count that included the gate_rows copy, and failed where PE was synchronized only through the Activation instruction before it.

Read before the verdict: src/wan/output.py:1-75, src/common/lines.py:1-80, src/common/base.py:1-75, src/wan/mod.py:1-80, src/common/lines.py:76-130, src/wan/wide.py:1-60, src/schedule.py:1-75, src/wan/cross.py:1-70, src/wan/cross.py:71-135.
